# Will this change to a Trainium2 kernel pass its check?

The kernel runs 3 model parts in a row (w2v, aftf, olmo1) on the 8 cores of one Trainium2 chip. It is written with Tile and Bass and kept as a source tree under src/, which a build step joins into one file. The check builds it, runs it in the instruction-level simulator with the race detector on, and compares the outputs with a reference. The source before the change passes.

## The change

~~~diff
--- a/src/common/mlp.py
+++ b/src/common/mlp.py
@@ -44,16 +44,16 @@
             s.last(e, out, a.pair[3])
             banks.give(e.tick(copy(out[:, r0 : r0 + nr, T * (j % 4) : T * (j % 4) + T], ps.rearrange("p (s t) -> p s t", t=T))))
             yield
-def run(K, p, ups=(), downs=(), beside=None, loads=()):
+def run(K, p, ups=(), downs=(), beside=None, loads=(), each=1):
     a = K.A
     with section(K, f"mlp_{p.hid}_{len(ups)}{len(downs)}") as s:
         banks = Banks(K, s)
         if beside:
             beside.into(s, (4,))
-        for other, steps in ((None, up(K, s, p, banks, ups)), (beside, down(K, s, p, banks, downs))):
+        for steps in (up(K, s, p, banks, ups), down(K, s, p, banks, downs)):
             for _ in steps:
                 if banks.i == 1:
                     K.stream.put(K, s, loads, (s.pe, 1))
-                if other:
-                    other.step()
+                for _ in range(each if beside else 0):
+                    beside.step()
 
--- a/src/olmo1/enter.py
+++ b/src/olmo1/enter.py
@@ -1,6 +1,5 @@
 from src.common import norms
 from src.common.section import section
-from src.common.types import ALU
 from src.olmo1.config import EPS
 def run(K, y):
     nc, a = K.nc, K.A
@@ -13,7 +12,7 @@
         s.last(s.pool, a["power"])
 def columns(K):
     nc, a = K.nc, K.A
-    z, z3, vec = a["zg2"], a["z3_s"], a["vec3"]
+    z, z3 = a["zg2"], a["z3_s"]
     x = z[0:32, :].rearrange("p (f k) -> p f k", k=8)
     with section(K, "columns_olmo1") as s:
         for half, clock in enumerate((s.dve, s.act)):
@@ -21,13 +20,9 @@
             for k in range(4):
                 step = nc.tensor.transpose(ps[:, 32 * k : 32 * k + 32], x[:, :, 4 * half + k], a["ident"][0:32, 0:32])
             clock.wait(s.pe.tick(step))
-            for k in range(8):
-                c, src = 8 * (k // 4) + 4 * half + k % 4, ps[:, 32 * (k % 4) : 32 * (k % 4) + 32]
-                if half:
-                    step = nc.scalar.mul(z3[:, c, :], src, vec[:, c : c + 1])
-                else:
-                    step = nc.vector.tensor_scalar(out=z3[:, c, :], in0=src, scalar1=vec[:, c : c + 1], scalar2=None, op0=ALU.mult)
-            s.free(clock.tick(step), z3, a.pair[2], vec)
+            copy = (nc.vector.tensor_copy, nc.scalar.copy)[half]
+            step = copy(z3[:, 4 * half : 4 * half + 4, :], ps[:, 0:128].rearrange("p (k t) -> p k t", k=4))
+            s.free(clock.tick(step), z3, a.pair[2])
         for h in range(2):
             step = nc.vector.tensor_copy(a["y2c"][:, 4 * h : 4 * h + 4, :].rearrange("p s n -> p (s n)"), a["y2"][0:32, :])
         s.dve.tick(step)
--- /dev/null
+++ b/src/olmo1/fold.py
@@ -0,0 +1,22 @@
+from src.common.types import ACTF, ALU
+class Fold:
+    def __init__(self, K, c):
+        self.K, self.c, self.i, self.added = K, c, 0, []
+        self.todo = [(w, k) for w in ("up", "gate") for k in range(8)]
+    def into(self, s, _):
+        self.s, self.added = s, []
+    def step(self):
+        if self.i == len(self.todo):
+            return
+        (w, k), a, s = self.todo[self.i], self.K.A, self.s
+        low, high, g, t = a[f"{w}{self.c}0"], a[f"{w}{self.c}1"], a["vec3"], a[f"ft{self.c}{self.i % 2}"]
+        nc = self.K.nc
+        s.act.wait(*self.added[-2:-1])
+        done = s.act.tick(nc.scalar.activation(out=t[:, :], in_=high[:, k, :], func=ACTF.Copy, scale=g[:, 8 + k : 9 + k]))
+        s.dve.wait(done)
+        step = nc.vector.scalar_tensor_tensor(out=low[:, k, :], in0=low[:, k, :], scalar=g[:, k : k + 1], in1=t[:, :], op0=ALU.mult, op1=ALU.add)
+        self.added.append(s.dve.tick(step))
+        s.last(s.act, high, g, t)
+        s.last(s.dve, low, g, t)
+        self.i += 1
+
--- a/src/olmo1/gateup.py
+++ b/src/olmo1/gateup.py
@@ -8,11 +8,11 @@
         for j in range(2):
             ps, sg = a.pair[(2 * q + j) % 4], a[f"sg{j}"]
             for i, w in enumerate(("gate", "up")):
-                for c in range(16):
-                    piece = a[f"{w}{half}{c // 8}"]
-                    lhsT = piece[:, c % 8, :].rearrange("p (m j) -> p m j", j=4)[:, :, 2 * (q % 2) + j]
+                for c in range(8):
+                    piece = a[f"{w}{half}0"]
+                    lhsT = piece[:, c, :].rearrange("p (m j) -> p m j", j=4)[:, :, 2 * (q % 2) + j]
                     s.last(s.pe, piece)
-                    step = nc.tensor.matmul(ps[:, i, 0:256], lhsT=lhsT, rhs=z[:, :, 32 * c : 32 * c + 32], start=c == 0, stop=c == 15)
+                    step = nc.tensor.matmul(ps[:, i, 0:256], lhsT=lhsT, rhs=z[:, :, 32 * c : 32 * c + 32], start=c == 0, stop=c == 7)
                 full = s.pe.tick(step)
                 if s.pe.n == 1:
                     K.stream.put(K, s, loads, full)
--- a/src/olmo1/plan.py
+++ b/src/olmo1/plan.py
@@ -6,8 +6,10 @@
 PLAN = {
     **{n: (o * KB, (128, 8, 512), BF16, SINCE.get(n, 2), 15 if o < 16 else 16) for n, o in AT.items()},
     **{n: (o * KB, (128, 4, 4, 256), BF16, since, 17) for n, (o, since) in DOWN.items()},
-    "z3_s": (67 * KB, (128, 16, 32), BF16, 15, 16),
-    "z3_d": (135 * KB, (128, 8, 512), BF16, 11, 16),
+    **{f"ft0{i}": ((16 + 2 * i) * KB, (128, 512), F32, 6, 6) for i in range(2)},
+    **{f"ft1{i}": ((62 + 2 * i) * KB, (128, 512), F32, 12, 15) for i in range(2)},
+    "z3_s": (67 * KB, (128, 8, 32), BF16, 15, 16),
+    "z3_d": (135 * KB, (128, 8, 256), BF16, 11, 16),
     "sel": (44 * KB, (32, 224), BF16, 14, 17),
     "sel_f": (45 * KB, (32, 224), F32, 14, 14),
     "y2c": (102 * KB, (32, 8, 256), BF16, 15, 16),
--- a/src/schedule.py
+++ b/src/schedule.py
@@ -6,6 +6,7 @@
 from src.common.context import Kernel
 from src.olmo1 import down, gateup
 from src.olmo1 import enter as olmo1_enter
+from src.olmo1 import fold as olmo1_fold
 from src.olmo1 import load as olmo1_load
 from src.olmo1 import plan as olmo1_plan
 from src.w2v import attend, load, qkv
@@ -46,22 +47,24 @@
         both = attend.Attend(K, (w2v.A, w2v.B))
         attend.steps(K, both, 12)
         scatter(K, "mixA_d", "mixA_s")
+        olmo1_load.cast(K)
         attend.steps(K, both, 4)
         project.matmuls(K, A)
         project.norm(K, A)
         project.columns(K, A)
         gather(K, "hA_d", "hA_s")
+        load_(K, "olmo1_0", olmo1_load.gate_up(K, "gate00", "gate01", "up00", "up01"))
         attend.steps(K, both, 4)
-        mlp.run(K, A, range(4), loads=olmo1_load.gate_up(K, "gate00", "gate01", "up00", "up01"))
-        mlp.run(K, A, downs=range(4))
+        fold = olmo1_fold.Fold(K, 0)
+        mlp.run(K, A, range(4), beside=fold, each=2)
+        mlp.run(K, A, downs=range(4), beside=fold)
         scatter(K, "pA_d0", "pA_s0")
-        mlp.run(K, A, downs=range(4, 8))
+        mlp.run(K, A, downs=range(4, 8), beside=fold)
         pA = scatter(K, "pA_d1", "pA_s1", later=True)
         attend.steps(K, both, 5)
         pA()
         scatter(K, "mixB_d", "mixB_s")
         aftf_load.cast(K)
-        olmo1_load.cast(K)
     with exchange.round_of(K, 6, "x1_d", "hB_d", "mix2_d", "h2_d0", "h2_d1", "y0_root"):
         finish.run(K, A, ("stg2", 0))
         enter.run(K, a["yA"])
@@ -75,39 +78,41 @@
         warm.run(K, 40)
         mix.run(K, aftf_load.late(K))
         scatter(K, "mix2_d", "mix2_s")
-        mlp.run(K, B, range(3))
+        mlp.run(K, B, (0, 1), loads=olmo1_load.gate_up(K, "up10"))
         project.matmuls(K, P)
         project.norm(K, P)
-        mlp.run(K, B, (3,))
+        mlp.run(K, B, (2,))
         for p in (C, D):
             project.columns(K, p)
             gather(K, p.hd, p.h)
         stores.send_stripes(K, a["y0_root"], w2v.A.stripes, a["yA"])
-        mlp.run(K, B, downs=(0, 1, 2, 3))
-    with exchange.round_of(K, 3, "p2_0_d0", "p2_0_d1", "z3_d"):
-        mlp.run(K, C, range(4), range(4), loads=olmo1_load.gate_up(K, "gate10", "up10", "up11") + olmo1_load.down(K, "dn00", "dn01"))
+        mlp.run(K, B, (3,), (0, 1))
+    with exchange.round_of(K, 5, "p2_0_d0", "p2_0_d1", "z3_d", "pB_d0", "pB_d1"):
+        mlp.run(K, C, range(4), range(4), loads=olmo1_load.gate_up(K, "gate10", "up11"))
         scatter(K, "p2_0_d0", "p2_0_s0")
         mlp.run(K, C, downs=range(4, 8))
         scatter(K, "p2_0_d1", "p2_0_s1")
-        mlp.run(K, D, range(4))
+        mlp.run(K, B, downs=(2, 3, 4))
         finish.run(K, C, ("stg2", 2))
         olmo1_enter.run(K, a["y2"])
-        mlp.run(K, B, downs=(4, 5))
+        mlp.run(K, B, downs=(5, 6))
         olmo1_enter.columns(K)
         z3 = gather(K, "z3_d", "z3_s", later=True)
-        mlp.run(K, B, downs=(6, 7))
-        mlp.run(K, D, downs=range(8))
+        mlp.run(K, B, downs=(7,))
+        fold = olmo1_fold.Fold(K, 1)
+        mlp.run(K, D, range(4), beside=fold, loads=olmo1_load.gate_up(K, "gate11"))
         z3()
-        load_(K, "olmo1_late", olmo1_load.gate_up(K, "gate11") + olmo1_load.down(K, "dn10"))
-    with exchange.round_of(K, 7, "hid3_d0", "hid3_d1", "pB_d0", "pB_d1", "p2_1_d0", "p2_1_d1", "res3"):
-        gateup.quarter(K, 0)
-        gather(K, "hid3_d0", "hid3_s0")
         scatter(K, "pB_d0", "pB_s0")
         scatter(K, "pB_d1", "pB_s1")
-        gateup.quarter(K, 1, olmo1_load.down(K, "dn11"))
+    with exchange.round_of(K, 5, "hid3_d0", "hid3_d1", "p2_1_d0", "p2_1_d1", "res3"):
+        gateup.quarter(K, 0, olmo1_load.down(K, "dn00", "dn01", "dn11"))
+        gather(K, "hid3_d0", "hid3_s0")
+        gateup.quarter(K, 1)
         gather(K, "hid3_d1", "hid3_s1")
+        mlp.run(K, D, downs=range(8), beside=fold, each=2)
         scatter(K, "p2_1_d0", "p2_1_s0")
         scatter(K, "p2_1_d1", "p2_1_s1")
+        load_(K, "olmo1_late", olmo1_load.down(K, "dn10"))
         scatter(K, "res3", "y2c")
         down.selector(K)
     with exchange.round_of(K, 6, "hid3_d2", "hid3_d3", "y0_root", "y1_root", "y2_root0", "y2_root1"):
~~~

## Review

In which order do the rounds, loads and MLP runs stand before the change in lines 1 to 80 of src/schedule.py?

~~~text
$ cat -n src/schedule.py | sed -n '1,80p'
1	from src.aftf import enter, mix, near
2	from src.aftf import groups as aftf_groups
3	from src.aftf import load as aftf_load
4	from src.aftf import plan as aftf_plan
5	from src.common import arena, consts, exchange, finish, mlp, project, stores, warm
6	from src.common.context import Kernel
7	from src.olmo1 import down, gateup
8	from src.olmo1 import enter as olmo1_enter
9	from src.olmo1 import load as olmo1_load
10	from src.olmo1 import plan as olmo1_plan
11	from src.w2v import attend, load, qkv
12	from src.w2v import enter as w2v_enter
13	from src.w2v import config as w2v
14	from src.w2v import plan as w2v_plan
15	from src.w2v.groups import GROUP
16	PLAN = {**consts.PLAN, **w2v_plan.PLAN, **aftf_plan.PLAN, **olmo1_plan.PLAN}
17	def run(tc, ins, outs):
18	    nc = tc.nc
19	    with nc.sbuf_tensor("arena", [128, arena.SIZE // 4], arena.F32) as slab:
20	        K = Kernel(tc, ins, outs, arena.Arena(nc, slab, PLAN))
21	        with tc.manual_schedule():
22	            stages(K)
23	def stages(K):
24	    a, load_ = K.A, K.stream.issue
25	    A, B, (C, D), P = GROUP["A"], GROUP["B"], aftf_groups.STRIPES, aftf_groups.PROJECT
26	    load_(K, "first", load.first(K))
27	    K.read_rank()
28	    load.norm_vectors(K)
29	    consts.make(K)
30	    load_(K, "heads", load.entered(K) + load.heads(K) + aftf_load.positions(K) + load.kept(K))
31	    load.other_vectors(K)
32	    with exchange.round_of(K, 6, "h0_1", "mixA_d", "mixB_d", "hA_d", "pA_d0", "pA_d1"):
33	        load.cast(K, 0, 16)
34	        w2v_enter.run(K)
35	        gather(K, "h0_1", "h0_s")
36	        load.biases(K)
37	        load.cast(K, 16, 39)
38	        near.weigh(K)
39	        qkv.run(K, 0)
40	        near.flip(K)
41	        load.residual(K)
42	        qkv.run(K, 1, load.second(K) + aftf_load.early(K))
43	        aftf_load.vectors(K)
44	        olmo1_load.vectors(K)
45	        aftf_load.biases(K)
46	        both = attend.Attend(K, (w2v.A, w2v.B))
47	        attend.steps(K, both, 12)
48	        scatter(K, "mixA_d", "mixA_s")
49	        attend.steps(K, both, 4)
50	        project.matmuls(K, A)
51	        project.norm(K, A)
52	        project.columns(K, A)
53	        gather(K, "hA_d", "hA_s")
54	        attend.steps(K, both, 4)
55	        mlp.run(K, A, range(4), loads=olmo1_load.gate_up(K, "gate00", "gate01", "up00", "up01"))
56	        mlp.run(K, A, downs=range(4))
57	        scatter(K, "pA_d0", "pA_s0")
58	        mlp.run(K, A, downs=range(4, 8))
59	        pA = scatter(K, "pA_d1", "pA_s1", later=True)
60	        attend.steps(K, both, 5)
61	        pA()
62	        scatter(K, "mixB_d", "mixB_s")
63	        aftf_load.cast(K)
64	        olmo1_load.cast(K)
65	    with exchange.round_of(K, 6, "x1_d", "hB_d", "mix2_d", "h2_d0", "h2_d1", "y0_root"):
66	        finish.run(K, A, ("stg2", 0))
67	        enter.run(K, a["yA"])
68	        project.matmuls(K, B)
69	        project.columns(K, aftf_groups.ENTER)
70	        x1 = gather(K, "x1_d", "x1_s", later=True)
71	        project.norm(K, B)
72	        project.columns(K, B)
73	        x1()
74	        gather(K, "hB_d", "hB_s")
75	        warm.run(K, 40)
76	        mix.run(K, aftf_load.late(K))
77	        scatter(K, "mix2_d", "mix2_s")
78	        mlp.run(K, B, range(3))
79	        project.matmuls(K, P)
80	        project.norm(K, P)
~~~

Round one ends in olmo1_load.cast at line 64, and gate00 to up01 are fed at line 55. Which tiles does src/olmo1/plan.py place, at which offsets and in which phases?

~~~text
$ cat -n src/olmo1/plan.py | sed -n '1,60p'
1	from src.common.types import BF16, F32
2	KB = 1024
3	AT = {"gate00": 0, "gate01": 8, "up00": 46, "up01": 54, "gate10": 86, "gate11": 94, "up10": 16, "up11": 114}
4	SINCE = {"gate10": 10, "gate11": 12, "up10": 11, "up11": 13}
5	DOWN = {"dn00": (70, 13), "dn01": (78, 13), "dn10": (26, 15), "dn11": (165, 16)}
6	PLAN = {
7	    **{n: (o * KB, (128, 8, 512), BF16, SINCE.get(n, 2), 15 if o < 16 else 16) for n, o in AT.items()},
8	    **{n: (o * KB, (128, 4, 4, 256), BF16, since, 17) for n, (o, since) in DOWN.items()},
9	    "z3_s": (67 * KB, (128, 16, 32), BF16, 15, 16),
10	    "z3_d": (135 * KB, (128, 8, 512), BF16, 11, 16),
11	    "sel": (44 * KB, (32, 224), BF16, 14, 17),
12	    "sel_f": (45 * KB, (32, 224), F32, 14, 14),
13	    "y2c": (102 * KB, (32, 8, 256), BF16, 15, 16),
14	    "res3": (122 * KB, (32, 8, 256), BF16, 15, 17),
15	    **{f"hid3_s{q}": ((62 + q) * KB, (128, 2, 256), BF16, 16, 17) for q in range(4)},
16	    **{f"hid3_d{q}": ((127, 156, 0, 8)[q] * KB, (128, 8, 512), BF16, 16, 17) for q in range(4)},
17	    "sg0": (193 * KB, (128, 256), F32, 16, 16),
18	    "sg1": (194 * KB, (128, 256), F32, 16, 16),
19	    **{f"y3_{i}": (66 * KB + 512 * i, (128, 256), BF16, 17, 17) for i in range(2)},
20	    "vec3": (197 * KB + 320, (128, 16), F32, 0, 15),
21	    "vec3_b": (197 * KB + 384, (128, 16), BF16, 0, 5),
22	}
~~~

The plan gives every tile an offset and two phase numbers, and the change adds ft00 and ft01 at 16 and 18 KB in phase 6, and ft10 and ft11 at 62 and 64 KB in phases 12 to 15. How does src/common/arena.py use the phases?

~~~text
$ cat -n src/common/arena.py | sed -n '1,80p'
1	from src.common.types import BF16, F32
2	SIZE = 207 * 1024
3	PAIRS = 4
4	def width(shape, dtype):
5	    n = 4 if dtype == F32 else 2
6	    for d in shape[1:]:
7	        n *= d
8	    return n
9	def check(plan):
10	    rows = [(o, o + width(s, t), a, b, n) for n, (o, s, t, a, b) in plan.items()]
11	    for i, (lo, hi, a, b, n) in enumerate(rows):
12	        assert hi <= SIZE and lo % 32 == 0, f"{n} ends at {hi}"
13	        for lo2, hi2, a2, b2, n2 in rows[:i]:
14	            assert hi <= lo2 or hi2 <= lo or b < a2 or b2 < a, f"{n} and {n2} share bytes in stages {max(a, a2)}..{min(b, b2)}"
15	class Arena:
16	    def __init__(self, nc, slab, plan):
17	        check(plan)
18	        base = nc.lookup_mloc(slab).addr
19	        self.t = {n: nc.alloc_sbuf_tensor_at(n, list(s), t, offset=base + o) for n, (o, s, t, _, _) in plan.items()}
20	        for name, shape in (("y0_root", [1280, 1024]), ("y1_root", [512, 1024]), ("y2_root0", [128, 2048]), ("y2_root1", [128, 2048])):
21	            self.t[name] = nc.dram_tensor(name, shape, BF16)
22	        self.pair = [nc.alloc_psum_tensor(f"pair{i}", [128, 2, 512], F32) for i in range(PAIRS)]
23	    def __getitem__(self, name):
24	        return self.t[name]
25	    def bank(self, i):
26	        return self.pair[i // 2][:, i % 2, :]
27	    def half(self, i):
28	        return self.pair[i // 2][:, i % 2, :].bitcast(BF16)
~~~

The function check at lines 9 to 14 tests size, alignment and shared bytes in overlapping declared stages, and does not see real order. What do section, last, free, tick and wait do in src/common/section.py?

~~~text
$ cat -n src/common/section.py | sed -n '1,80p'
1	from contextlib import contextmanager
2	ENGINES = ("tensor", "scalar", "vector", "gpsimd")
3	def whole(t):
4	    return t[tuple(slice(None) for _ in t.shape)]
5	class Clock:
6	    def __init__(self, section, engine, sem):
7	        self.section, self.engine, self.sem, self.n, self.seen = section, engine, sem, 0, {}
8	    def tick(self, step):
9	        step.then_inc(self.sem, 1)
10	        self.n += 1
11	        return self, self.n
12	    def wait(self, *marks):
13	        for clock, n in marks:
14	            if clock.section is self.section and self.seen.get(clock, 0) < n:
15	                self.seen[clock] = n
16	                self.engine.wait_ge(clock.sem, n)
17	class Section:
18	    def __init__(self, nc, sems, done):
19	        self.done, self.at_end, self.loads = done, {}, {}
20	        self.sp = Clock(self, nc.sync, None)
21	        self.clocks = [Clock(self, getattr(nc, e), sem) for e, sem in zip(ENGINES, sems)]
22	        self.pe, self.act, self.dve, self.pool = self.clocks
23	    def free(self, mark, *tensors):
24	        self.done.setdefault((mark[0].sem, mark[1]), []).extend(map(whole, tensors))
25	    def last(self, clock, *tensors):
26	        for t in tensors:
27	            self.at_end[clock, t.name] = t
28	    def close(self):
29	        for (clock, _), t in self.at_end.items():
30	            self.free((clock, clock.n), t)
31	        for c in self.clocks:
32	            if c.n:
33	                self.done.setdefault((c.sem, c.n), [])
34	@contextmanager
35	def section(K, name):
36	    done = {}
37	    with K.nc.named_scope(name), K.tc.tile_critical(name=name, done=done):
38	        s = Section(K.nc, K.sems, done)
39	        yield s
40	        s.close()
~~~

Clock.wait at line 14 acts on marks of its own section alone, and Section.close at lines 28 to 33 hands the last marks to tile_critical. How many steps do up and down of src/common/mlp.py yield, and on which engines do they copy?

~~~text
$ cat -n src/common/mlp.py | sed -n '1,60p'
1	from src.common.section import section
2	from src.common.types import ACTF
3	def chunks(T):
4	    n = 8 if 8 * T <= 512 else 4
5	    return [(r, n) for r in range(0, 8, n)]
6	class Banks:
7	    def __init__(self, K, s):
8	        self.K, self.s, self.i, self.emptied = K, s, 0, []
9	    def take(self, n):
10	        self.s.pe.wait(*self.emptied[-2:-1] if self.i > 1 else ())
11	        self.i += 1
12	        return self.K.A.bank(6 + (self.i - 1) % 2)[:, 0:n]
13	    def give(self, mark):
14	        self.emptied.append(mark)
15	        return mark
16	def up(K, s, p, banks, tiles):
17	    nc, a, T = K.nc, K.A, p.T
18	    h, w, hid = a[p.hd], a[p.wup], a[p.hid]
19	    for j in tiles:
20	        for r0, nr in chunks(T):
21	            ps = banks.take(nr * T)
22	            for k in range(8):
23	                cols = h[:, r0 : r0 + nr, T * k : T * k + T]
24	                mm = nc.tensor.matmul(ps, lhsT=w[:, k, 128 * j : 128 * j + 128], rhs=cols, start=k == 0, stop=k == 7)
25	            s.act.wait(s.pe.tick(mm))
26	            b, out = a[p.vec][:, p.bup + j : p.bup + j + 1], hid[:, j, r0 * T : r0 * T + nr * T]
27	            s.last(s.pe, h, w)
28	            s.last(s.act, hid, a[p.vec], a.pair[3])
29	            banks.give(s.act.tick(nc.scalar.activation(out=out, in_=ps, func=ACTF.Gelu_apprx_tanh, bias=b)))
30	            yield
31	def down(K, s, p, banks, tiles):
32	    nc, a, T = K.nc, K.A, p.T
33	    w, hid = a[p.wdn], a[p.hid]
34	    s.pe.wait(*banks.emptied[-1:])
35	    for j in tiles:
36	        for r0, nr in chunks(T):
37	            ps = banks.take(nr * T)
38	            for k in range(4):
39	                mm = nc.tensor.matmul(ps, lhsT=w[:, k, 128 * j : 128 * j + 128], rhs=hid[:, k, r0 * T : r0 * T + nr * T], start=k == 0, stop=k == 3)
40	            e, copy = ((s.dve, nc.vector.tensor_copy), (s.act, nc.scalar.copy))[banks.i % 2]
41	            e.wait(s.pe.tick(mm))
42	            out = a[f"{p.ps}{j // 4}"]
43	            s.last(s.pe, w, hid)
44	            s.last(e, out, a.pair[3])
45	            banks.give(e.tick(copy(out[:, r0 : r0 + nr, T * (j % 4) : T * (j % 4) + T], ps.rearrange("p (s t) -> p s t", t=T))))
46	            yield
47	def run(K, p, ups=(), downs=(), beside=None, loads=()):
48	    a = K.A
49	    with section(K, f"mlp_{p.hid}_{len(ups)}{len(downs)}") as s:
50	        banks = Banks(K, s)
51	        if beside:
52	            beside.into(s, (4,))
53	        for other, steps in ((None, up(K, s, p, banks, ups)), (beside, down(K, s, p, banks, downs))):
54	            for _ in steps:
55	                if banks.i == 1:
56	                    K.stream.put(K, s, loads, (s.pe, 1))
57	                if other:
58	                    other.step()
~~~

The file shows one yield per tile and chunk, so the count of fold steps depends on T. Which pages in docs/ describe tile_critical and its done argument?

~~~text
$ grep -rnE 'tile_critical|done=|manual_schedule' docs
(library or docs, not printed)
~~~

The hits in docs/trainium-docs/programming-models/02-tile.md at lines 118, 135, 147 and 160 describe critical sections. What do its lines 116 to 180 promise about entry waits and same-section order?

~~~text
$ cat -n docs/trainium-docs/programming-models/02-tile.md | sed -n '116,180p'
(library or docs, not printed)
~~~

By the page, the instructions of a body get no waits from Tile against each other; with done=, outside bodies and at their edges, Tile orders accesses to tensors that alloc_sbuf_tensor_at put on shared bytes under different names. The hazards are the fold reading gate11 in its own load's section, the bytes of ft10 and ft11, the round counts 5 and 5, and an unfinished fold; hid3_s0 to hid3_s3 start at 62 to 65 KB, on ft10 and ft11. Which tiles does src/aftf/plan.py place, above all hid, ps and p2 tiles of C and D?

~~~text
$ cat -n src/aftf/plan.py | sed -n '1,60p'
1	from src.common.types import BF16, F32
2	KB = 1024
3	PLAN = {
4	    "pos": (42 * KB, (128, 4, 512), BF16, 0, 9),
5	    "nearT": (156 * KB + 256, (128, 1280), BF16, 0, 10),
6	    "wq2": (22 * KB, (128, 8, 128), BF16, 0, 10),
7	    "wk2": (24 * KB, (128, 8, 128), BF16, 0, 10),
8	    "wv2": (20 * KB, (128, 8, 128), BF16, 0, 10),
9	    "wup2": (26 * KB, (128, 8, 512), BF16, 0, 14),
10	    "wdn2": (34 * KB, (128, 4, 1024), BF16, 0, 14),
11	    "wo2": (70 * KB, (128, 8, 1024), BF16, 8, 12),
12	    "x1_s": (123 * KB + 512, (128, 8, 64), BF16, 8, 10),
13	    "x1_d": (135 * KB, (128, 8, 512), BF16, 7, 10),
14	    "heT": (62 * KB, (128, 512), BF16, 10, 10),
15	    "hvT": (63 * KB, (128, 512), BF16, 10, 10),
16	    "sig": (64 * KB, (128, 512), BF16, 10, 10),
17	    "heN": (65 * KB, (128, 4, 128), BF16, 10, 10),
18	    "hvN": (66 * KB, (128, 4, 128), BF16, 10, 10),
19	    "rden": (114 * KB, (128, 512), F32, 10, 10),
20	    "mix2_s": (119 * KB, (128, 8, 64), BF16, 10, 12),
21	    "mix2_d": (120 * KB, (128, 8, 64), BF16, 10, 12),
22	    "xC": (110 * KB, (64, 1024), F32, 8, 15),
23	    "zg2": (205 * KB, (64, 1024), BF16, 8, 15),
24	    **{f"h2_s{h}": (124 * KB + 512 + 512 * h, (128, 8, 32), BF16, 12, 14) for h in range(2)},
25	    **{f"h2_d{h}": ((127 + 4 * h) * KB, (128, 8, 256), BF16, 10, 14) for h in range(2)},
26	    **{f"hid2_{h}": ((155 + 2 * h) * KB, (128, 4, 256), BF16, 14, 14) for h in range(2)},
27	    **{f"p2_{h}_s{j}": ((165 + 8 * h + 2 * j) * KB, (128, 8, 128), BF16, 14, 15) for h in range(2) for j in range(2)},
28	    **{f"p2_{h}_d{j}": ((169 + 8 * h + 2 * j) * KB, (128, 8, 128), BF16, 10, 15) for h in range(2) for j in range(2)},
29	    "y2": (42 * KB, (64, 1024), BF16, 15, 17),
30	    "bo2": (199 * KB, (64, 1024), BF16, 5, 8),
31	    "bd2": (201 * KB, (64, 1024), BF16, 5, 15),
32	    "vec2": (197 * KB + 160, (128, 40), F32, 0, 15),
33	    "vec2_b": (198 * KB, (128, 40), BF16, 0, 7),
34	    "stg2": (197 * KB + 512, (128, 3, 16), F32, 4, 15),
35	    "negmax": (198 * KB + 512, (128, 8), F32, 0, 10),
36	    "bkrow": (198 * KB + 128, (1, 128), BF16, 0, 10),
37	}
~~~

The two plans place hid2_1 at 157 KB and hid3_d1 at 156 KB with 128x8x512 BF16, so 8 KB; the change moves the downs of D behind gather of hid3_d1. Does src/aftf/groups.py name hid2_1 as the hid of D, and which T do C and D have?

~~~text
$ cat -n src/aftf/groups.py | sed -n '1,40p'
1	from types import SimpleNamespace
2	from src.aftf.config import BA, BM, BUP, EPS, GA, GM, MINE
3	ENTER = SimpleNamespace(T=MINE, at=0, z="zg2", h="x1_s", vec="vec2", gain=GA, bias=BA, banks=(4, 5))
4	PROJECT = SimpleNamespace(T=MINE, mix="mix2_d", w="wo2", x="xC", z="zg2", scratch="stg2", row=1, eps=EPS, after="bd2")
5	def stripe(h):
6	    return SimpleNamespace(
7	        T=32, at=32 * h, z="zg2", h=f"h2_s{h}", vec="vec2", gain=GM, bias=BM, banks=((4, 5), (0, 2))[h], hd=f"h2_d{h}", wup="wup2", hid=f"hid2_{h}", bup=BUP,
8	        wdn="wdn2", ps=f"p2_{h}_s", pd=f"p2_{h}_d", x="xC", y="y2",
9	    )
10	STRIPES = (stripe(0), stripe(1))
~~~

Line 7 names hid2_1 as the hid of D with T=32, so one chunk: up calls the fold step 4 times, downs 8 times 2, and of the 16 steps 12 are left for the downs. hid2_1 spans 157 to 159 KB, inside hid3_d1. Which lines in lib/concourse deal with uninitialized or foreign memory reads?

~~~text
$ grep -rnE 'uninit|never written|another tensor|last writer|wrong tensor|different tensor|unwritten|memory_owner|owner' lib/concourse
(library or docs, not printed)
~~~

The hits show a flag check_uninitialized_reads at line 176 of lib/concourse/timeline_sim.py, and no owner of SBUF bytes. Where else in lib/concourse is the read check set, named or raised?

~~~text
$ grep -rnE 'check_uninitialized_reads|[Ss]tale[_ ]?[Rr]ead|UninitializedRead|uninitialized_read|bytes of another|alias.*(read|stale)' lib/concourse
(library or docs, not printed)
~~~

The hits include lib/concourse/bass_interp_rust.pyi lines 453, 465 and 1131, and lib/concourse/timeline_sim.py line 287. These single lines do not show whether the bytes of another tensor count. What do the lines around 440 to 480 of lib/concourse/bass_interp_rust.pyi say about the check of reads?

~~~text
$ cat -n lib/concourse/bass_interp_rust.pyi | sed -n '425,485p'
(library or docs, not printed)
~~~

Lines 461 to 465 show a default check that raises on bytes last written through another tensor. The alias rule of 02-tile.md orders accesses but restores no bytes. Does the check on the changed kernel raise at the read of hid2_1?

## Verdict

1. The change folds vec3 into the weights, reads half the rows in gateup and moves the downs of D from before round four to behind gather of hid3_d1.
2. Fold: t has two buffers; ACT waits for the add two steps back, DVE waits for ACT. Fold 1 makes 4 steps in the ups of D, in up10 and up11, so it leaves gate11, loaded there, untouched; the downs call step 8*2 times, which covers the 12 steps left.
3. Counts: both changed rounds list 5 names and make 5 sends.
4. ft10 and ft11 (62 to 66 KB) overlie hid3_s0 to hid3_s3, but hold nothing across steps; by 02-tile.md line 154, with done=, Tile orders accesses to tensors that alloc_sbuf_tensor_at put on shared bytes under different names, outside section bodies and at their edges.
5. Main risk: stripe(1) uses hid2_1, at 157 to 159 KB, declared for stage 14 alone (aftf/plan.py line 26). hid3_d1 starts at 156 KB and takes 8*512*2 bytes, 8 KB, so it covers hid2_1. Before, the downs read hid2_1 ahead of the round. Now gather fills hid3_d1 first, and mlp.py line 39 then reads hid2_1 on PE. The function check of arena.py compares declared stages, so it stays silent.
6. Alias order likely puts that read behind the arrival, so neither race nor cycle is expected. By default ShadowMemory (bass_interp_rust.pyi lines 461 to 465) raises when a read meets bytes that another tensor wrote last.

Forecast: bad read.

## The check

~~~text
tile_stack_w2v_aftf_olmo1.py: 37 modules, 1196 lines
E   concourse.bass_interp.WorkerFailure: Worker process crashed during simulation: 1 (exit code 1), 2 (exit code 1), 3 (exit code 1), 4 (exit code 1), 5 (exit code 1), 6 (exit code 1), 7 (exit code 1), 8 (exit code 1)
E   Worker 1 raised RuntimeError: Attempt to read data for sbuf tensor timed_kernel/hid2_1_184 (id: 97) accessed memory that's potentially conflicting with
E     - timed_kernel/hid3_d1_228 (debug: Some(OpDebugInfo(OpDebugInfoData { op_name: None, tensorizer_id: None, filename: Some("tile_stack_w2v_aftf_olmo1.py"), lineno: Some(396), bass_funcname: Some("common_arena__Arena.__init__"), kernel_name: Some("test_tile_stack_w2v_aftf_olmo1:timed_kernel"), 
E    [len(self.mem_ids) = 149]
E   caused by RuntimeError: in instruction I-2780: OpDebugInfo(OpDebugInfoData { op_name: None, tensorizer_id: None, filename: Some("tile_stack_w2v_aftf_olmo1.py"), lineno: Some(525), bass_funcname: Some("common_mlp__down"), kernel_name: Some("test_tile_stack_w2v_aftf_olmo1:timed_kernel/mlp_hid2_1_08"), 
E   (The other workers' errors are in this exception's `raised`, and on stderr.)
1 failed
~~~

## Finding the cause

The output confirms it: down of mlp_hid2_1_08 reads hid2_1 where hid3_d1 wrote last. A new place for 2 KB, live from the ups of D to its downs, would end the overlap; wk2 at 24 to 26 KB ends at stage 10. Do lines 43 to 50 of src/w2v/plan.py use those bytes?

~~~text
$ cat -n src/w2v/plan.py | sed -n '40,50p'
40	    **{f"pA_d{h}": (173 * KB + 4096 * h, (128, 8, 256), BF16, 0, 8) for h in range(2)},
41	    **{f"pB_s{h}": (181 * KB + 6144 * h, (128, 8, 384), BF16, 11, 13) for h in range(2)},
42	    **{f"pB_d{h}": (143 * KB + 6144 * h, (128, 8, 384), BF16, 11, 13) for h in range(2)},
43	    "yA": (193 * KB, (64, 1024), BF16, 8, 10),
44	    "yB": (195 * KB, (96, 1024), BF16, 13, 14),
45	    "vec1_b": (199 * KB, (128, 40), BF16, 0, 1),
46	    "vec1": (197 * KB, (128, 40), F32, 0, 13),
47	    "bo1": (66 * KB, (96, 1024), BF16, 0, 1),
48	    "bd1": (68 * KB, (96, 1024), BF16, 0, 13),
49	    "st1": (62 * KB + 512, (128, 6, 16), F32, 0, 1),
50	    "stg1": (197 * KB + 768, (128, 2, 16), F32, 4, 13),
~~~

Which lines in src/ use wk2?

~~~text
$ grep -rnE 'wk2|wq2|wv2|"w[kqv]|w\}2|hid2_' src
src/aftf/mix.py:32:        k, full = project(K, s, 0, "wk2", a["bkrow"][:, :])
src/aftf/mix.py:38:        v, full = project(K, s, 1, "wv2")
src/aftf/mix.py:42:        q, full = project(K, s, 2, "wq2")
src/aftf/mix.py:55:        s.last(s.pe, a["x1_d"], a["wk2"], a["wv2"], a["wq2"], a["bkrow"], a["ones"], a["ident"], a["nearT"])
src/aftf/groups.py:7:        T=32, at=32 * h, z="zg2", h=f"h2_s{h}", vec="vec2", gain=GM, bias=BM, banks=((4, 5), (0, 2))[h], hd=f"h2_d{h}", wup="wup2", hid=f"hid2_{h}", bup=BUP,
src/aftf/plan.py:6:    "wq2": (22 * KB, (128, 8, 128), BF16, 0, 10),
src/aftf/plan.py:7:    "wk2": (24 * KB, (128, 8, 128), BF16, 0, 10),
src/aftf/plan.py:8:    "wv2": (20 * KB, (128, 8, 128), BF16, 0, 10),
src/aftf/plan.py:26:    **{f"hid2_{h}": ((155 + 2 * h) * KB, (128, 4, 256), BF16, 14, 14) for h in range(2)},
src/w2v/plan.py:9:    "wq1": (121 * KB, (128, 8, 128), BF16, 0, 1),
src/w2v/plan.py:10:    "wk1": (123 * KB, (128, 8, 128), BF16, 0, 1),
src/w2v/plan.py:11:    "wv1": (125 * KB, (128, 8, 128), BF16, 0, 1),
src/w2v/qkv.py:14:        vT = biased(K, s, a["vT"], 0, a.pair[0], BV, s.pe.tick(columns(K, a.pair[0], "wv1", b)))
src/w2v/qkv.py:16:        biased(K, s, kT, BLOCK * b, a.pair[1], BK, s.pe.tick(columns(K, a.pair[1], "wk1", b)))
src/w2v/qkv.py:17:        queries(K, s, b, s.pe.tick(columns(K, a.pair[2], "wq1", b)))
src/w2v/qkv.py:24:        s.last(s.pe, a[f"h0_{b}"], a["wk1"], a["wq1"], a["wv1"], a["vT"], a["ident"])
~~~

The grep shows wk2 in src/aftf/mix.py and in line 7 of src/aftf/plan.py. What does src/olmo1/plan.py now declare, and does any tile cover 24 to 26 KB?

~~~text
$ cat -n src/olmo1/plan.py | sed -n '1,26p'
1	from src.common.types import BF16, F32
2	KB = 1024
3	AT = {"gate00": 0, "gate01": 8, "up00": 46, "up01": 54, "gate10": 86, "gate11": 94, "up10": 16, "up11": 114}
4	SINCE = {"gate10": 10, "gate11": 12, "up10": 11, "up11": 13}
5	DOWN = {"dn00": (70, 13), "dn01": (78, 13), "dn10": (26, 15), "dn11": (165, 16)}
6	PLAN = {
7	    **{n: (o * KB, (128, 8, 512), BF16, SINCE.get(n, 2), 15 if o < 16 else 16) for n, o in AT.items()},
8	    **{n: (o * KB, (128, 4, 4, 256), BF16, since, 17) for n, (o, since) in DOWN.items()},
9	    **{f"ft0{i}": ((16 + 2 * i) * KB, (128, 512), F32, 6, 6) for i in range(2)},
10	    **{f"ft1{i}": ((62 + 2 * i) * KB, (128, 512), F32, 12, 15) for i in range(2)},
11	    "z3_s": (67 * KB, (128, 8, 32), BF16, 15, 16),
12	    "z3_d": (135 * KB, (128, 8, 256), BF16, 11, 16),
13	    "sel": (44 * KB, (32, 224), BF16, 14, 17),
14	    "sel_f": (45 * KB, (32, 224), F32, 14, 14),
15	    "y2c": (102 * KB, (32, 8, 256), BF16, 15, 16),
16	    "res3": (122 * KB, (32, 8, 256), BF16, 15, 17),
17	    **{f"hid3_s{q}": ((62 + q) * KB, (128, 2, 256), BF16, 16, 17) for q in range(4)},
18	    **{f"hid3_d{q}": ((127, 156, 0, 8)[q] * KB, (128, 8, 512), BF16, 16, 17) for q in range(4)},
19	    "sg0": (193 * KB, (128, 256), F32, 16, 16),
20	    "sg1": (194 * KB, (128, 256), F32, 16, 16),
21	    **{f"y3_{i}": (66 * KB + 512 * i, (128, 256), BF16, 17, 17) for i in range(2)},
22	    "vec3": (197 * KB + 320, (128, 16), F32, 0, 15),
23	    "vec3_b": (197 * KB + 384, (128, 16), BF16, 0, 5),
24	}
~~~

The looks show wk2 as the tile on 24 to 26 KB, read in src/aftf/mix.py and declared until stage 10; lines 43 to 50 of the w2v plan and the olmo1 plan leave those bytes free. Does hid2_1 at 24 KB let the downs of D read their own data, and does any other fault follow?

The message names hid2_1, read in down of mlp_hid2_1_08, with bytes last written by hid3_d1. src/aftf/plan.py line 26 puts hid2_1 at 157 KB, 4*256*2 bytes or 2 KB, and hid3_d1 takes 156 KB plus 8*512*2 bytes or 8 KB. The ups of D fill hid2_1 in round three. The change moved mlp.run(K, D, downs=range(8)) behind gather of hid3_d1 in round four, so the arriving stripes replace hid2_1 before PE reads it. The declared stage 14 alone was not raised, so the function check of arena.py saw no overlap. At 24 KB lies wk2, whose last use is in src/aftf/mix.py in round two; hid2_1 may live there until stage 16. hid2_0 keeps its place, since the downs of C end in round three.

~~~diff
--- a/src/aftf/plan.py
+++ b/src/aftf/plan.py
@@ -23,7 +23,7 @@
     "zg2": (205 * KB, (64, 1024), BF16, 8, 15),
     **{f"h2_s{h}": (124 * KB + 512 + 512 * h, (128, 8, 32), BF16, 12, 14) for h in range(2)},
     **{f"h2_d{h}": ((127 + 4 * h) * KB, (128, 8, 256), BF16, 10, 14) for h in range(2)},
-    **{f"hid2_{h}": ((155 + 2 * h) * KB, (128, 4, 256), BF16, 14, 14) for h in range(2)},
+    **{f"hid2_{h}": ((155, 24)[h] * KB, (128, 4, 256), BF16, 14, 14 + 2 * h) for h in range(2)},
     **{f"p2_{h}_s{j}": ((165 + 8 * h + 2 * j) * KB, (128, 8, 128), BF16, 14, 15) for h in range(2) for j in range(2)},
     **{f"p2_{h}_d{j}": ((169 + 8 * h + 2 * j) * KB, (128, 8, 128), BF16, 10, 15) for h in range(2) for j in range(2)},
     "y2": (42 * KB, (64, 1024), BF16, 15, 17),
~~~

The kernel likely builds and passes: hid2_1 then shares bytes with wk2 alone among the printed plan lines, and its reads should find what the ups of D wrote. Besides ft10 and ft11 on hid3_s0 to hid3_s3, no other overlap in the moved downs is seen in the lines read, but one remains possible.

~~~text
tile_stack_w2v_aftf_olmo1.py: 37 modules, 1196 lines
Relative error of output 0 in the simulator: 3.564e-03
Relative error of output 1 in the simulator: 4.761e-03
Relative error of output 2 in the simulator: 5.763e-03
1 passed
~~~

## Why

In src/aftf/plan.py, hid2_1 lay at 157 KB with 2 KB, inside hid3_d1 of src/olmo1/plan.py, at 156 KB with 8 KB. The change to src/schedule.py moved the downs of D behind the gather of hid3_d1, while the ups of D, which fill hid2_1, stayed in the round before. The declared stage of hid2_1 stayed 14, so check in src/common/arena.py, which compares declared stages, raised no overlap. The run stopped in down of mlp_hid2_1_08, reading hid2_1 and naming hid3_d1 as potentially conflicting. Moving hid2_1 to 24 KB and extending its declared stage to 16, with the new order kept, passed; the runs do not test these two edits apart.

With hid2_1 and hid3_d1 on shared bytes, downs ahead of the gather held and downs behind it failed, while on separate bytes the later downs held.

Read before the verdict: src/schedule.py:1-80, src/olmo1/plan.py:1-60, src/common/arena.py:1-80, src/common/section.py:1-80, src/common/mlp.py:1-60, docs/trainium-docs/programming-models/02-tile.md:116-180, src/aftf/plan.py:1-60, src/aftf/groups.py:1-40, lib/concourse/bass_interp_rust.pyi:425-485.
